# Will this change to a Trainium2 kernel pass its check?

The kernel runs 3 model parts in a row (gpt2xl, stablelm, starcoder3) on the 8 cores of one Trainium2 chip. It is written with Tile and Bass and kept as a source tree under src/, which a build step joins into one file. The check builds it, runs it in the instruction-level simulator with the race detector on, and compares the outputs with a reference. The source before the change passes.

## The change

~~~diff
--- a/src/gpt2xl/front.py
+++ b/src/gpt2xl/front.py
@@ -15,12 +15,11 @@
         w = {"V": loads.heads(m, s, m.wv, "w_v")}
         x.append(loads.x(m, s, 3))
         bv = vectors.of_values(m, s)
+        x.append(loads.x(m, s, 4))
         w["Q"] = loads.heads(m, s, m.wq, "w_q")
-        x.append(loads.x(m, s, 4))
         x.append(loads.x(m, s, 5))
         stage = vectors.of_heads(m, s)
         w["K"] = loads.heads(m, s, m.wk, "w_k")
-        loads.up(m, s)
         vectors.rest(m, s)
         g_a = None
         scaled, centred, turned, xhat_free, leave, used, cols = {}, {}, {}, {}, {}, 0, None
@@ -33,8 +32,6 @@
             elif step[0] == "C":
                 g_a = g_a or consts.turned(m, s, m.stage1, m.cols1, 0, 26, m.bank[4])
                 centred[b] = norm1.centre(m, s, b, scaled[b], xhat_free.get(b - 3))
-                if b == 5:
-                    loads.big(m, s, centred[5])
             elif step[0] == "T":
                 turned[b], xhat_free[b] = norm1.turn(m, s, b, centred[b], g_a)
                 if b == 0:
@@ -49,5 +46,9 @@
                 cols = cols or consts.turned(m, s, m.stage1b, m.cols1, 26, 4, bank, stage)
                 ready = [mark for i in range(3) for mark in turned[3 * b + i]]
                 wt, dst, bias = (m.wq, m.QT, 26) if step[0] == "Q" else (m.wk, m.KTr, 28)
+                if step == "K01":
+                    loads.out(m, s, m.pe.mark(), centred[5])
+                if step == "Q10":
+                    loads.up(m, s, m.pe.mark())
                 qkv.heads(m, s, wt, dst, bias, b, int(step[2]), bank, cols, w[step[0]], *ready)
 
--- a/src/gpt2xl/loads.py
+++ b/src/gpt2xl/loads.py
@@ -6,13 +6,14 @@
 def heads(m, s, dst, name):
     w = m.ins["gpt2xl_" + name]
     return m.stream.load(s, dst, tiled(dst[:, :, 0:192], w[:, bass.ds(m.pid * 192, 192)]) + tiled(dst[:, :, 192:256], w[:, 1536:1600]))
-def up(m, s):
-    m.stream.load(s, m.wup, tiled(m.wup, m.ins["gpt2xl_w_up"]))
-def big(m, s, *x_read):
+def out(m, s, *after):
+    m.stream.load(s, m.wo, tiled(m.wo, m.ins["gpt2xl_w_o"]), *after)
+def up(m, s, *after):
+    m.stream.load(s, m.wup, tiled(m.wup, m.ins["gpt2xl_w_up"]), *after)
+def down(m, s):
     w = m.ins["gpt2xl_w_down"]
     m.stream.load(s, m.wdn, tiled(m.wdn, w[0:768, :]))
     m.stream.load(s, m.wdn6, [(m.wdn6[32 * n:32 * n + 32, :], w[768:800, 400 * n:400 * n + 400]) for n in range(4)])
-    m.stream.load(s, m.wo, tiled(m.wo, m.ins["gpt2xl_w_o"]), *x_read)
 def owned(m, s):
     parts = []
     for b in range(c.BLOCKS):
--- a/src/schedule.py
+++ b/src/schedule.py
@@ -32,6 +32,7 @@
     front.run(m)
     with section(m, "own") as s:
         rows = loads.owned(m, s)
+        loads.down(m, s)
         keys3.load(m, s, m.Kn, "k_past")
         hidden2.weights(m, s)
         constants3.signed_sine(m, s)
~~~

## Review

The diff moves the loads of m.wup, m.wo, m.wdn and m.wdn6 and adds waits on m.pe.mark() to those of m.wo and m.wup; m.wo keeps its wait on centred[5]. This look greps those four tiles and m.stream over src, from the names in the diff: where are they placed in memory, who reads them, and which lines use the stream?

~~~text
$ grep -rnE '\b(wup|wo|wdn|wdn6|stream)\b' src
src/main.py:5:from src.common.stream import Stream
src/main.py:29:        m.stream = Stream(m)
src/starcoder3/enter.py:38:    m.stream.load(s, m.x3own, [(m.x3own, m.x3[:, bass.ds(m.pid * 384, 384)])], whole, reads=(m.x3,))
src/starcoder3/keys.py:6:    return m.stream.load(s, dst, parts, *after)
src/schedule.py:4:from src.common.stream import tiled
src/schedule.py:21:        m.stream.load(s, dst, tiled(dst, m.ins[name]), *after)
src/schedule.py:96:        m.stream.load(s, m.b3w, [(m.b3w[:, a:a + n], wide(name)) for a, name, n in ((0, "b_q", 384), (384, "b_k", 32), (416, "b_v", 32))])
src/schedule.py:97:        m.stream.load(s, m.bo3w, [(m.bo3w, wide("b_o"))])
src/gpt2xl/down.py:8:            nc.tensor.matmul(banks[n].f32[:, 0:size], hid[:, f, at:at + 128], m.wdn[:, f, a:a + size], start=f == 0, stop=False)
src/gpt2xl/down.py:12:        marks.append(m.pe.tick(nc.tensor.matmul(banks[n].f32[:, 0:size], hid[rows, 6, at:at + 128], m.wdn6[rows, :], start=False, stop=True,
src/gpt2xl/down.py:15:    s.last(m.pe, hid, m.wdn, m.wdn6)
src/gpt2xl/project.py:28:        pairs = [(m.mixT[:, k, :], m.wo[:, k, a:a + size]) for k in range(c.KT)]
src/gpt2xl/plan.py:25:    m.wo = p("wo", "A", 0, [128, c.KT, c.D])
src/gpt2xl/plan.py:26:    m.wup = p("wup", "B", 0, [128, c.KT, c.FF])
src/gpt2xl/plan.py:27:    m.wdn = p("wdn", "B", 20800, [128, 6, c.D])
src/gpt2xl/plan.py:28:    m.wdn6 = p("wdn6", "B", 40000, [128, 400])
src/gpt2xl/vectors.py:16:    return m.stream.load(s, m.bv, [(m.bv[:, 0:192], wide(v[bass.ds(m.pid * 192, 192)])), (m.bv[:, 192:256], wide(v[1536:1600]))])
src/gpt2xl/vectors.py:18:    return m.stream.load(s, m.stage1b, heads(m, 0, m.ins["gpt2xl_b_q"]) + heads(m, 1, m.ins["gpt2xl_b_k"]))
src/gpt2xl/vectors.py:24:    m.stream.load(s, m.stage1c, parts)
src/gpt2xl/vectors.py:28:    m.stream.load(s, m.stage2, parts)
src/gpt2xl/vectors.py:30:        m.stream.load(s, dst, [(dst, i["starcoder3_" + name][0:1, :].to_broadcast([72, 64]))])
src/gpt2xl/up.py:10:        w = m.wup[:, :, 128 * f:128 * f + 128] if f < 6 else m.wup6
src/gpt2xl/pads.py:18:    for t in (m.wo, m.wup):
src/gpt2xl/pads.py:20:    s.last(m.pool, m.wo, m.wup)
src/gpt2xl/pads.py:23:    src = m.wup[:, :, 768:800].unsqueeze(2).to_broadcast([128, c.KT, 4, 32])
src/gpt2xl/pads.py:25:    s.last(m.pool, m.wup, m.wup6)
src/gpt2xl/loads.py:2:from src.common.stream import tiled
src/gpt2xl/loads.py:5:    return m.stream.load(s, m.xt[b], [(m.xt[b], m.ins["gpt2xl_x"][128 * b:128 * b + 128, :])], by=by)
src/gpt2xl/loads.py:8:    return m.stream.load(s, dst, tiled(dst[:, :, 0:192], w[:, bass.ds(m.pid * 192, 192)]) + tiled(dst[:, :, 192:256], w[:, 1536:1600]))
src/gpt2xl/loads.py:10:    m.stream.load(s, m.wup, tiled(m.wup, m.ins["gpt2xl_w_up"]))
src/gpt2xl/loads.py:13:    m.stream.load(s, m.wdn, tiled(m.wdn, w[0:768, :]))
src/gpt2xl/loads.py:14:    m.stream.load(s, m.wdn6, [(m.wdn6[32 * n:32 * n + 32, :], w[768:800, 400 * n:400 * n + 400]) for n in range(4)])
src/gpt2xl/loads.py:15:    m.stream.load(s, m.wo, tiled(m.wo, m.ins["gpt2xl_w_o"]), *x_read)
src/gpt2xl/loads.py:21:    return m.stream.load(s, m.xown, parts), m.stream.load(s, m.rowb, [(m.rowb, m.ins["gpt2xl_b_o"][None, :].partition_broadcast(96))])
src/gpt2xl/loads.py:23:    return m.stream.load(s, m.rowd, [(m.rowd, m.ins["gpt2xl_b_down"][None, :].partition_broadcast(96))])
src/stablelm/hidden.py:3:from src.common.stream import tiled
src/stablelm/hidden.py:9:    m.stream.load(s, m.wg, tiled(m.wg, g[:, 0:640]))
src/stablelm/hidden.py:10:    m.stream.load(s, m.wu, tiled(m.wu, u[:, 0:640]))
src/stablelm/hidden.py:11:    m.stream.load(s, m.wgu, tiled(m.wgu[:, :, 0:64], g[:, 640:704]) + tiled(m.wgu[:, :, 64:128], u[:, 640:704]))
~~~

Lines 25 to 28 of src/gpt2xl/plan.py place m.wo in region A at 0 and m.wup, m.wdn, m.wdn6 in region B at 0, 20800 and 40000; readers are in down.py, project.py, up.py and pads.py, and the stream comes from src/common/stream.py. This look reads the whole plan, from those lines: which other tiles share these bytes of A and B?

~~~text
$ cat -n src/gpt2xl/plan.py | sed -n '1,60p'
1	from src.common.arena import F32
2	from src.gpt2xl import config as c
3	def place(m):
4	    p = m.arena.place
5	    m.hT = [p(f"hT{h}", "D", h * 9984, [128, c.KT, c.HALF]) for h in range(2)]
6	    m.h2T = [p(f"h2T{h}", "D", h * 9984, [128, 8, c.KT, 48]) for h in range(2)]
7	    m.recv = [p(f"recv{b}", "D", b * 3200, [128, c.D]) for b in range(c.BLOCKS)]
8	    m.wq, m.wk, m.wv = (p(f"w{n}", "E", 6656 * i, [128, c.KT, 256]) for i, n in enumerate("qkv"))
9	    m.xt = [p(f"xt{b}", "A", 3200 * b, [128, c.D]) for b in range(c.BLOCKS)]
10	    m.xhat = [p(f"centred{i}", "F", 3072 + 3200 * i, [128, c.D]) for i in range(3)]
11	    m.PT = [p(f"PT{i}", "F", 7680 + 4608 * i, [128, 6, c.HALF]) for i in range(2)]
12	    m.mix = [p(f"mix{h}", "F", 16896 + 1536 * h, [128, 3, 256]) for h in range(2)]
13	    m.mixown = p("mixown", "F", 0, [96, 8, 192])
14	    m.mix24 = p("mix24", "F", 3072, [96, 8, 64])
15	    m.mixT = p("mixT", "F", 4096, [128, c.KT, 96])
16	    m.xhat2 = p("xhat2", "F", 7680, [96, c.D])
17	    m.h2own = p("h2own", "F", 10880, [128, 2, c.KT, 48])
18	    m.part = [p(f"part{b}", "F", 3200 * b, [128, c.D]) for b in range(c.BLOCKS)]
19	    m.QT = [p(f"QT{h}", "G", 3072 * h, [128, c.SLOTS, c.HALF]) for h in range(2)]
20	    m.KTr = [p(f"KTr{h}", "G", 6144 + 3072 * h, [128, c.SLOTS, c.HALF]) for h in range(2)]
21	    m.V = p("V", "G", 12288, [128, c.BLOCKS, c.SLOTS, 65])
22	    m.hid = [p(f"hid{h}", "G", 5376 * h, [128, c.FT, c.HALF]) for h in range(2)]
23	    m.y0 = p("y0own", "G", 10752, [96, c.D])
24	    m.xres = p("xres", "H", 0, [96, c.D], F32)
25	    m.wo = p("wo", "A", 0, [128, c.KT, c.D])
26	    m.wup = p("wup", "B", 0, [128, c.KT, c.FF])
27	    m.wdn = p("wdn", "B", 20800, [128, 6, c.D])
28	    m.wdn6 = p("wdn6", "B", 40000, [128, 400])
29	    m.wup6 = p("wup6", "F", 13408, [128, c.KT, 128])
30	    m.xown = p("xown", "D", 0, [96, c.D])
31	    m.rowb = p("rowb", "D", 3200, [96, c.D])
32	    m.rowd = p("rowd", "G", 10752, [96, c.D])
33	    m.stage1 = p("stage1", "H", 0, [26, 128])
34	    m.stage1b = p("stage1b", "H", 256, [4, 128])
35	    m.stage1c = p("stage1c", "H", 512, [33, 128])
36	    m.st = [p(f"st{i}", "K", at, [128, 4, 6], F32) for i, at in enumerate((2304, 2112))]
37	    m.mv = [p(f"mv{i}", "K", at, [128, 4], F32) for i, at in enumerate((2400, 2208))]
38	    m.mx = [p(f"mx{i}", "K", at, [128, 3, 2], F32) for i, at in enumerate((1760, 1824))]
39	    m.negm = p("negm", "K", 2432, [128, c.SLOTS, c.BLOCKS])
40	    m.rinv = [p(f"rinv{i}", "K", at, [128, 3], F32) for i, at in enumerate((2496, 2240))]
41	    m.bv = p("bv", "K", 2528, [128, 256])
~~~

The plan shows m.xt[b] at A 3200*b under m.wo at A 0, and m.xown, m.rowb in D over m.recv and m.hT; it does not show other models' tiles in A or B. src/main.py line 5 names src/common/stream.py. This look reads it: which queue and semaphore does a load use, and how are waits for earlier users of the bytes attached?

~~~text
$ cat -n src/common/stream.py | sed -n '1,60p'
1	from src.common.lines import Line
2	RING = 8
3	class Stream:
4	    def __init__(self, m):
5	        self.m, self.n = m, 0
6	        self.slots = [Line(m, f"load{i}", None, step=16) for i in range(RING)]
7	        m.lines += self.slots
8	    def load(self, s, dst, parts, *after, reads=(), by=None):
9	        slot, line = self.slots[self.n % RING], by or self.m.sp
10	        self.n += 1
11	        if slot.n:
12	            line.wait(slot.mark())
13	        line.wait(*after)
14	        for to, src in parts:
15	            mark = slot.tick(line.e.dma_start(to, src))
16	        s.last(slot, dst, *reads)
17	        return mark
18	def tiled(dst, src):
19	    n, rest = divmod(src.shape[0], 128)
20	    parts = [(dst[:, 0:n, :], src[0:n * 128, :].rearrange("(k p) n -> p k n", p=128))]
21	    return parts + ([(dst[0:rest, n, :], src[n * 128:, :])] if rest else [])
~~~

The plan calls m.arena.place and the diff calls m.pe.mark(), neither of which is defined in the lines seen. This look greps the class and def lines of src/common, starting from those names: in which files and lines are place, mark, tick, last and the waits defined?

~~~text
$ grep -rnE '^class |^ *def |^from|^import' src/common
src/common/flip.py:1:from concourse import mybir
src/common/flip.py:4:def transposes(m, s, src, tiles, banks, split, *ready):
src/common/flip.py:21:def scaled(m, s, flipped, dst, gains, biases, *free, first=None):
src/common/flip.py:37:def copied(m, s, line, dst, ps, mark, bank, *free):
src/common/norm.py:1:from concourse import mybir
src/common/norm.py:4:def stats(m, s, src, chunks, st, mv, ready, again=0):
src/common/norm.py:10:def aggregate(m, s, st, mv, n, mark, again=0):
src/common/norm.py:18:def scales(m, s, mv, eps, mark, bias=True):
src/common/norm.py:29:def centred(m, s, line, out, src, mv, *ready):
src/common/warm.py:1:def keep(m, s, bank, n, *ready):
src/common/arena.py:1:from concourse import mybir
src/common/arena.py:16:class Bank:
src/common/arena.py:17:    def __init__(self, nc, n):
src/common/arena.py:21:class Arena:
src/common/arena.py:22:    def __init__(self, nc):
src/common/arena.py:28:    def place(self, name, zone, at, shape, dtype=BF16):
src/common/gemm.py:1:def chain(m, s, out, bank, pairs, *ready):
src/common/gemm.py:13:def twins(m, s, rows, cols, bank, pairs, *ready):
src/common/lines.py:1:from contextlib import contextmanager
src/common/lines.py:2:class Line:
src/common/lines.py:3:    def __init__(self, m, name, engine, step=1):
src/common/lines.py:6:    def tick(self, inst):
src/common/lines.py:10:    def wait(self, *marks):
src/common/lines.py:16:    def mark(self):
src/common/lines.py:18:    def settle(self):
src/common/lines.py:20:class Section:
src/common/lines.py:21:    def __init__(self, m, serial):
src/common/lines.py:23:    def last(self, line, *tensors):
src/common/lines.py:27:    def fill(self, done):
src/common/lines.py:35:def section(m, name):
src/common/lines.py:43:def make(m):
src/common/stream.py:1:from src.common.lines import Line
src/common/stream.py:3:class Stream:
src/common/stream.py:4:    def __init__(self, m):
src/common/stream.py:8:    def load(self, s, dst, parts, *after, reads=(), by=None):
src/common/stream.py:18:def tiled(dst, src):
src/common/tables.py:1:from src.common.arena import BF16, F32
src/common/tables.py:2:def place(m):
src/common/consts.py:1:from concourse import mybir
src/common/consts.py:2:from src.common.arena import BF16, F32
(55 lines in all)
~~~

In stream.py lines 8 to 17 a load waits on its ring slot's own earlier mark and on the marks in after, issues on m.sp unless by is given, and then registers dst through s.last; no line there looks up other users of the bytes. The def list names src/common/lines.py. This look reads it: what do mark, wait and the section's closing do?

~~~text
$ cat -n src/common/lines.py | sed -n '1,60p'
1	from contextlib import contextmanager
2	class Line:
3	    def __init__(self, m, name, engine, step=1):
4	        self.name, self.e, self.sem, self.step = name, engine, m.tc.alloc_semaphore("line_" + name), step
5	        self.n, self.seen, self.part = 0, {}, None
6	    def tick(self, inst):
7	        inst.then_inc(self.sem, self.step)
8	        self.n += self.step
9	        return self, self.n, self.part
10	    def wait(self, *marks):
11	        for mark in marks:
12	            if mark is None or mark[2] != self.part or self.seen.get(mark[0].name, 0) >= mark[1]:
13	                continue
14	            self.seen[mark[0].name] = mark[1]
15	            self.e.wait_ge(mark[0].sem, mark[1])
16	    def mark(self):
17	        return self, self.n, self.part
18	    def settle(self):
19	        self.wait(self.mark())
20	class Section:
21	    def __init__(self, m, serial):
22	        self.m, self.ends, self.serial = m, {}, serial
23	    def last(self, line, *tensors):
24	        for t in tensors:
25	            name = t.tensor.name
26	            self.ends.setdefault(name, [self.m.arena.whole[name], {}])[1][line.name] = (line, line.n)
27	    def fill(self, done):
28	        for t, by in self.ends.values():
29	            for line, n in by.values():
30	                done.setdefault((line.sem, n), []).append(t)
31	        for line in self.m.lines:
32	            if line.n:
33	                done.setdefault((line.sem, line.n), [])
34	@contextmanager
35	def section(m, name):
36	    done, s = {}, Section(m, m.sections)
37	    m.sections += 1
38	    for line in m.lines:
39	        line.n, line.seen, line.part = 0, {}, s.serial
40	    with m.tc.tile_critical(name=name, done=done):
41	        yield s
42	        s.fill(done)
43	def make(m):
44	    nc = m.nc
45	    m.sections = 0
46	    m.pe, m.act, m.dve, m.pool, m.sp = (
47	        Line(m, n, e) for n, e in (("pe", nc.tensor), ("act", nc.scalar), ("dve", nc.vector), ("pool", nc.gpsimd), ("sp", nc.sync)))
48	    m.lines = [m.pe, m.act, m.dve, m.pool, m.sp]
~~~

lines.py shows that a wait is dropped when the mark is of another section (line 12), that mark returns the count so far issued (line 17), and that sections are Tile criticals (line 40). Hazards so far: m.wo over m.xt still being read, the m.sp order blocking on marks. This look reads the front, the file of the first hunk: in which order do the steps and loads stand?

~~~text
$ cat -n src/gpt2xl/front.py | sed -n '1,60p'
1	from src.common import consts, warm
2	from src.common.lines import section
3	from src.gpt2xl import config as c
4	from src.gpt2xl import loads, norm1, pads, qkv, vectors
5	ORDER = ("S0 S1 C0 S2 T0 C1 S3 T1 V0 C2 S4 T2 v0 V1 C3 S5 T3 v1 V2 C4 Q00 v2 T4 C5 Q01 T5 K00 K01 "
6	         "V3 v3 V4 v4 Q10 V5 v5 Q11 K10 K11").split()
7	def start(m):
8	    m.pid = m.nc.sync.partition_id()
9	    with section(m, "start") as s:
10	        for b in range(3):
11	            loads.x(m, s, b, by=m.act)
12	def run(m):
13	    with section(m, "front") as s:
14	        x = [None] * 3
15	        w = {"V": loads.heads(m, s, m.wv, "w_v")}
16	        x.append(loads.x(m, s, 3))
17	        bv = vectors.of_values(m, s)
18	        w["Q"] = loads.heads(m, s, m.wq, "w_q")
19	        x.append(loads.x(m, s, 4))
20	        x.append(loads.x(m, s, 5))
21	        stage = vectors.of_heads(m, s)
22	        w["K"] = loads.heads(m, s, m.wk, "w_k")
23	        loads.up(m, s)
24	        vectors.rest(m, s)
25	        g_a = None
26	        scaled, centred, turned, xhat_free, leave, used, cols = {}, {}, {}, {}, {}, 0, None
27	        for step in ORDER:
28	            b = int(step[1])
29	            if step[0] == "S":
30	                scaled[b] = norm1.statistics(m, s, b, x[b], centred.get(b - 2))
31	                if b == 5:
32	                    pads.attention(m, s)
33	            elif step[0] == "C":
34	                g_a = g_a or consts.turned(m, s, m.stage1, m.cols1, 0, 26, m.bank[4])
35	                centred[b] = norm1.centre(m, s, b, scaled[b], xhat_free.get(b - 3))
36	                if b == 5:
37	                    loads.big(m, s, centred[5])
38	            elif step[0] == "T":
39	                turned[b], xhat_free[b] = norm1.turn(m, s, b, centred[b], g_a)
40	                if b == 0:
41	                    warm.keep(m, s, m.bank[7], 5)
42	            elif step[0] == "v":
43	                leave[b](bv)
44	            else:
45	                bank, used = m.bank[4 + used % 4], used + 1
46	                if step[0] == "V":
47	                    leave[b] = qkv.values(m, s, b, bank, w["V"], *turned[b])
48	                    continue
49	                cols = cols or consts.turned(m, s, m.stage1b, m.cols1, 26, 4, bank, stage)
50	                ready = [mark for i in range(3) for mark in turned[3 * b + i]]
51	                wt, dst, bias = (m.wq, m.QT, 26) if step[0] == "Q" else (m.wk, m.KTr, 28)
52	                qkv.heads(m, s, wt, dst, bias, b, int(step[2]), bank, cols, w[step[0]], *ready)
~~~

In front.py C5 stands before K01 in ORDER, so centred[5] exists at the new wait, and PE's count there comes from steps already emitted; which lines read m.xt is not shown. This look reads src/gpt2xl/norm1.py, called on lines 30, 35 and 39: which engines read m.xt[b], and does centred[5] with PE's count cover all six?

~~~text
$ cat -n src/gpt2xl/norm1.py | sed -n '1,60p'
1	from src.common import flip, norm
2	from src.gpt2xl import config as c
3	def statistics(m, s, b, loaded, mv_free):
4	    mv = m.mv[b % 2]
5	    return norm.scales(m, s, mv, c.EPS, norm.stats(m, s, m.xt[b], c.CHUNKS, m.st[b % 2], mv, (loaded, mv_free)), bias=False)[0]
6	def centre(m, s, b, scaled, xhat_free):
7	    return norm.centred(m, s, m.dve, m.xhat[b % 3], m.xt[b], m.mv[b % 2], scaled, xhat_free)
8	def columns(m, gain, bias):
9	    return [lambda k, r, at=at: m.cols1[0:r, at + k:at + k + 1] for at in (gain, bias)]
10	def turn(m, s, b, mark, cols):
11	    banks = [m.bank[2 * (b % 2)], m.bank[2 * (b % 2) + 1]]
12	    tiles = [(128 * k, c.krows(k)) for k in range(c.KT)]
13	    ps = flip.transposes(m, s, m.xhat[b % 3], tiles, banks, 8, mark)
14	    gains, biases = columns(m, 0, 13)
15	    at = 128 * (b % 3)
16	    dst = lambda k: m.hT[b // 3][0:c.krows(k), k, at:at + 128]
17	    return flip.scaled(m, s, ps, dst, gains, biases, cols, first=m.act), ps[-1][1]
~~~

The plan puts m.wdn and m.wdn6 in zone B from 20800 to their end and m.wo in zone A, and the load of m.wdn now comes later, in section own. This look greps over src for zones A and B and for the sizes of zones, from plan.py lines 25 to 28: which other tiles are placed in those zones?

~~~text
$ grep -rnE '"[AB]"|ZONES|zone' src
src/starcoder3/plan.py:5:    m.KT3 = p("KT3", "A", 24576, [128, c.PAIRS, c.NJ, 128])
src/starcoder3/plan.py:8:    m.y0odd = p("y0odd", "B", 16896, [64, 1600])
src/starcoder3/plan.py:9:    m.w3 = p("w3", "B", 20800, [128, c.KT, 448])
src/starcoder3/plan.py:22:    m.q3 = p("q3", "B", 0, [24, 448], F32)
src/starcoder3/plan.py:23:    m.q72 = p("q72", "B", 1792, [72, 128], F32)
src/starcoder3/plan.py:24:    m.kn = p("kn", "B", 2304, [3, 256], F32)
src/starcoder3/plan.py:25:    m.vn = p("vn", "B", 3328, [3, 256], F32)
src/starcoder3/plan.py:26:    m.vnb = p("vnb", "B", 4352, [3, 256])
src/starcoder3/plan.py:27:    m.turn = [p(f"turn{i}", "B", 4864 + 512 * i, [72, 128], F32) for i in range(2)]
src/starcoder3/plan.py:29:    m.qr = p("qr", "B", 5888, [72, 128])
src/starcoder3/plan.py:30:    m.kr = p("kr", "B", 6144, [3, 256])
src/starcoder3/plan.py:31:    m.qT3 = p("qT3", "B", 6656, [128, 72])
src/starcoder3/plan.py:32:    m.kT3 = p("kT3", "B", 6816, [128, 2, 3])
src/starcoder3/plan.py:33:    m.mx3 = [p(f"mx3{i}", "B", 6848 + 160 * i, [128, 72]) for i in range(3)]
src/starcoder3/plan.py:34:    m.snb = p("snb", "B", 7328, [3, 72])
src/starcoder3/plan.py:35:    m.diag = p("diag", "B", 7488, [72, 72])
src/starcoder3/plan.py:36:    m.neg72 = p("neg72", "B", 7648, [72, 1], F32)
src/starcoder3/plan.py:37:    m.bo3w = p("bo3w", "B", 7680, [24, 384])
src/common/arena.py:28:    def place(self, name, zone, at, shape, dtype=BF16):
src/common/arena.py:32:        start = ZONE[zone] + at
src/gpt2xl/plan.py:9:    m.xt = [p(f"xt{b}", "A", 3200 * b, [128, c.D]) for b in range(c.BLOCKS)]
src/gpt2xl/plan.py:25:    m.wo = p("wo", "A", 0, [128, c.KT, c.D])
src/gpt2xl/plan.py:26:    m.wup = p("wup", "B", 0, [128, c.KT, c.FF])
src/gpt2xl/plan.py:27:    m.wdn = p("wdn", "B", 20800, [128, 6, c.D])
src/gpt2xl/plan.py:28:    m.wdn6 = p("wdn6", "B", 40000, [128, 400])
src/stablelm/plan.py:8:    m.wd2 = p("wd2", "A", 0, [128, c.FT, c.D])
src/stablelm/plan.py:11:    m.h1T = p("h1T", "B", 0, [128, 16, 256])
src/stablelm/plan.py:13:    m.part2 = [p(f"part2{n}", "B", 8448 + 2048 * n, [128, 1024]) for n in range(2)] + [p("part22", "B", 12544, [128, c.D])]
~~~

norm1.py lines 5 and 7 read m.xt through norm.stats and through norm.centred on m.dve, so centred[5] is a DVE mark; the zone grep shows m.w3 at B 20800 and m.KT3 at A 24576 of starcoder3 beside the moved tiles. This look reads src/schedule.py around the third hunk: in which sections are m.wo, m.wup, m.wdn and m.wdn6 loaded, padded and read?

~~~text
$ cat -n src/schedule.py | sed -n '12,80p'
12	from src.starcoder3 import enter as enter3
13	from src.starcoder3 import keys as keys3
14	from src.starcoder3 import output as output3
15	from src.starcoder3 import project as project3
16	from src.starcoder3 import rotary as rotary3
17	from src.starcoder3 import scores as scores3
18	from src.starcoder3 import values as values3
19	def weights(m, s, names, *after):
20	    for dst, name in names:
21	        m.stream.load(s, dst, tiled(dst, m.ins[name]), *after)
22	def prologue(m):
23	    front.start(m)
24	    vectors.first(m)
25	    consts.make(m)
26	    scratch = m.mixT.rearrange("p k t -> p (k t)")
27	    consts.pick(m, scratch[:, 0:128].rearrange("p (r a) -> p r a", r=8))
28	    constants3.pick8(m, scratch[0:64, 128:192].rearrange("p (r a) -> p r a", r=8))
29	    constants3.make(m)
30	    pads.first(m)
31	def gpt2xl_attention(m):
32	    front.run(m)
33	    with section(m, "own") as s:
34	        rows = loads.owned(m, s)
35	        keys3.load(m, s, m.Kn, "k_past")
36	        hidden2.weights(m, s)
37	        constants3.signed_sine(m, s)
38	        pads.later(m, s)
39	        consts.turned(m, s, m.stage1c, m.cols1, 30, 33, m.bank[6])
40	        staged = consts.turned(m, s, m.stage2, m.cols2, 0, 80, m.bank[7])
41	        project.residual(m, s, staged, rows)
42	def gpt2xl_middle(m, x):
43	    state = ({}, {}, {})
44	    attention.run_a(m, state)
45	    exchanges.scatter_mix(m, x, 0)
46	    attention.run_b(m, state)
47	    exchanges.scatter_mix(m, x, 1)
48	    with section(m, "project") as s:
49	        rowd = loads.bias_down(m, s)
50	        mixT = project.turned(m, s, m.bank[0:2])
51	        pads.repeated(m, s)
52	        mark = project.multiply(m, s, mixT, m.bank[2:6])
53	        ready = norm2.run(m, s, mark, m.bank[6:8] + m.bank[0:2])
54	        norm2.with_bias(m, s, (rowd,), ready)
55	    exchanges.gather_h2(m, x)
56	    with section(m, "keys") as s:
57	        keys3.turn(m, s, m.bank[2:6])
58	    with section(m, "up0") as s:
59	        up.run(m, s, 0, m.bank[0:4], lambda mark: (weights(m, s, [(m.wd2, "stablelm_w_down")], mark), keys3.load(m, s, m.V3, "v_past")))
60	    with section(m, "up1") as s:
61	        up.run(m, s, 1, m.bank[0:4])
62	def block(m, x, b, banks, before=None):
63	    with section(m, f"down{b}") as s:
64	        if before:
65	            before(s)
66	        down.run(m, s, b, banks)
67	    exchanges.scatter_part(m, x, b)
68	def gpt2xl_down(m, x):
69	    low, high = m.bank[0:4], m.bank[4:8]
70	    for b in range(3):
71	        block(m, x, b, (high, low)[b % 2])
72	    centred = {}
73	    def sums(s):
74	        mark = finish.run(m, s, (0, 1), low, c2.STATS, enter2.statistics(m, s))
75	        centred[0] = enter2.centre(m, s, mark)
76	    block(m, x, 3, low, sums)
77	    with section(m, "turn2") as s:
78	        enter2.turn(m, s, centred[0], m.bank[0])
79	    enter2.gather(m, x)
80	    enter3.gather_residual(m, x)
~~~

pads.py lines 18 to 25 of the first grep loop over m.wo and m.wup, take a view of m.wup and register m.wo, m.wup and m.wup6 with m.pool through s.last, and front.py line 32 calls pads.attention after S5. This look reads src/gpt2xl/pads.py: do the pads overlap rows that the moved loads write, and which section copies m.wup6 out of m.wup?

~~~text
$ cat -n src/gpt2xl/pads.py | sed -n '1,40p'
1	from src.gpt2xl import config as c
2	def first(m):
3	    for t in (m.wq, m.wk, m.wv, *m.hT):
4	        m.nc.gpsimd.memset(t[64:128, 12, :], 0.0)
5	def attention(m, s):
6	    g = m.nc.gpsimd
7	    m.pool.settle()
8	    for t in (*m.QT, *m.KTr):
9	        m.pool.tick(g.memset(t[64:128, :, :], 0.0))
10	    m.pool.settle()
11	    for t in m.KTr:
12	        m.pool.tick(g.memset(t[64:65, :, :], 1.0))
13	    m.pool.settle()
14	    m.pool.tick(g.memset(m.V[:, :, :, 64:65], 1.0))
15	    s.last(m.pool, m.V, *m.QT, *m.KTr)
16	def later(m, s):
17	    m.pool.settle()
18	    for t in (m.wo, m.wup):
19	        m.pool.tick(m.nc.gpsimd.memset(t[64:128, 12, :], 0.0))
20	    s.last(m.pool, m.wo, m.wup)
21	def repeated(m, s):
22	    m.pool.settle()
23	    src = m.wup[:, :, 768:800].unsqueeze(2).to_broadcast([128, c.KT, 4, 32])
24	    m.pool.tick(m.nc.gpsimd.tensor_copy(m.wup6.rearrange("p k (g n) -> p k g n", g=4), src))
25	    s.last(m.pool, m.wup, m.wup6)
~~~

pads.py lines 16 to 25 show the pads in section own on rows 64 to 128 of chunk 12 and the copy to m.wup6 in section project, schedule.py lines 33 to 51. Zone bases remain unread, so m.wdn in section own could share bytes with tiles of other zones. This look reads src/common/arena.py, named by the grep at lines 28 to 32: where do zones A and B start and end, and how are overlaps declared to Tile?

~~~text
$ cat -n src/common/arena.py | sed -n '1,50p'
1	from concourse import mybir
2	BF16, F32 = mybir.dt.bfloat16, mybir.dt.float32
3	P = 128
4	SLAB = 212_800
5	ZONE = dict(
6	    A=0,
7	    B=41_600,
8	    C=84_800,
9	    D=129_856,
10	    E=149_824,
11	    F=166_720,
12	    G=186_688,
13	    H=202_112,
14	    K=208_512,
15	)
16	class Bank:
17	    def __init__(self, nc, n):
18	        self.f32 = nc.alloc_psum_tensor(f"bank{n}", [P, 512], F32)[:]
19	        self.bf16 = self.f32.bitcast(BF16)
20	        self.freed = ()
21	class Arena:
22	    def __init__(self, nc):
23	        self.nc = nc
24	        self.base = (nc.sbuf_base + 31) // 32 * 32
25	        self.slab = nc.alloc_sbuf_tensor("slab", [P, SLAB], mybir.dt.uint8)
26	        self.bank = [Bank(nc, n) for n in range(8)]
27	        self.whole = {b.f32.tensor.name: b.f32 for b in self.bank}
28	    def place(self, name, zone, at, shape, dtype=BF16):
29	        size = 4 if dtype == F32 else 2
30	        for n in shape[1:]:
31	            size *= n
32	        start = ZONE[zone] + at
33	        assert start % 32 == 0 and start + size <= SLAB, (name, start, size)
34	        t = self.nc.alloc_sbuf_tensor_at(name, list(shape), dtype, offset=self.base + start)[:]
35	        self.whole[t.tensor.name] = t
36	        return t
~~~

arena.py puts A at 0 and B at 41600, so m.wo (13 chunks of 1600 two-byte values, 41600 bytes by the shape lines if KT is 13) likely ends where B begins; how Tile orders overlapping tiles was not shown. norm1.py lines 5 and 7 call src/common/norm.py. This look reads it: which engine reads m.xt in stats and centred, and does the DVE mark centred[5] follow those reads?

~~~text
$ cat -n src/common/norm.py | sed -n '1,45p'
1	from concourse import mybir
2	ALU = mybir.AluOpType
3	ACT = mybir.ActivationFunctionType
4	def stats(m, s, src, chunks, st, mv, ready, again=0):
5	    nc, n = m.nc, len(chunks)
6	    m.dve.wait(*ready)
7	    for i, (a, size) in enumerate(chunks):
8	        mark = m.dve.tick(nc.vector.bn_stats(st[:, i, :], src[:, a:a + size]))
9	    return aggregate(m, s, st, mv, n, mark, again)
10	def aggregate(m, s, st, mv, n, mark, again=0):
11	    nc = m.nc
12	    m.dve.wait(mark)
13	    if again:
14	        m.dve.wait(m.dve.tick(nc.vector.tensor_copy(st[:, n:n + again, :], st[:, 0:again, :])))
15	    mark = m.dve.tick(nc.vector.bn_aggr(mv[:, 0:2], st[:, 0:n + again, :]))
16	    s.last(m.dve, st, mv)
17	    return mark
18	def scales(m, s, mv, eps, mark, bias=True):
19	    g, lo, n = m.nc.gpsimd, mv.start_partition(), mv.shape[0]
20	    m.dve.wait(mark)
21	    m.pool.wait(m.dve.tick(m.nc.vector.tensor_scalar(mv[:, 1:2], mv[:, 1:2], eps, None, ALU.add)))
22	    root = m.pool.tick(g.tensor_tensor(mv[:, 2:3], mv[:, 1:2], m.minus_half[lo:lo + n, :], ALU.pow))
23	    s.last(m.dve, mv)
24	    if bias:
25	        m.pool.wait(root)
26	        mark = m.pool.tick(g.tensor_scalar(mv[:, 3:4], mv[:, 0:1], mv[:, 2:3], -1.0, ALU.mult, ALU.mult))
27	    s.last(m.pool, mv, m.minus_half)
28	    return root, mark
29	def centred(m, s, line, out, src, mv, *ready):
30	    line.wait(*ready)
31	    if line is m.act:
32	        inst = m.nc.scalar.activation(out, src, ACT.Identity, bias=mv[:, 3:4], scale=mv[:, 2:3])
33	    else:
34	        inst = m.nc.vector.tensor_scalar(out, src, mv[:, 0:1], mv[:, 2:3], ALU.subtract, ALU.mult)
35	    mark = line.tick(inst)
36	    s.last(line, out, src, mv)
37	    return mark
~~~

norm.py lines 6 to 8 and 33 to 36 show both reads of m.xt on DVE, and norm.scales line 28 returns root, so C5's mark follows the stats and centring of all six blocks in ORDER. Not shown: how Tile orders sections on overlapping tiles, and zones of Kn and hidden2.weights. Question for the check: does the changed kernel pass?

## Verdict

1. Change: x4 loads before w_q; wo waits at K01, wup at Q10; wdn and wdn6 move from front to own.
2. wo over xt: plan.py lines 9 and 25 share A 0. Before, centred[5] guarded the load; it still does, plus PE's count. norm.py lines 6-8 and 33-35 read xt on DVE; C5 follows S0 to S5 and C0 to C4 in ORDER. Closed.
3. Blocked m.sp: C5 precedes K01, and PE's mark is the count already emitted (lines.py 16-17). Loads needed by Q and K stand ahead of both waits. stream.py 11-12 waits for earlier loads of the slot. Closed on printed lines.
4. Counts: each slot's next load waits for its previous full count, so changed ring positions mix no increments. Closed for the section; lines.py 38-39 restart the Python counts in each section, and how the semaphores follow is unread.
5. wdn later: it lies at B 20800, wdn6 at B 40000. Its printed readers are in down.py, run from the down sections after own. Printed B tiles of starcoder3 and stablelm were not traced to section; Kn and hidden2 zones were not printed. Likely safe.
6. Pads: pads.py 16-19 writes rows 64-128 of chunk 12 in own; tiled writes the lower rows there. wup6 copies wup in project, two or more sections after front; Tile's ordering through done is unread, thus open but likely.
7. The weightiest risk, wo over xt, comes out ordered.

Forecast: passes.

## The check

~~~text
tile_stack_gpt2xl_stablelm_starcoder3.py: 43 modules, 1492 lines
Relative error of output 0 in the simulator: 3.959e-03
Relative error of output 1 in the simulator: 5.572e-03
Relative error of output 2 in the simulator: 6.179e-03
1 passed
~~~

## What the pass rests on

The check printed "1 passed", so the answer to the last question is yes. m.wo lies over m.xt at A 0, and its load at K01 carries m.pe.mark() and centred[5]. norm1.py line 13 passes the centring mark to flip.transposes. This look reads src/common/flip.py: does PE wait on that mark before T5's transposes, so that either mark alone covers the reads?

~~~text
$ cat -n src/common/flip.py | sed -n '1,36p'
1	from concourse import mybir
2	ALU = mybir.AluOpType
3	ACT = mybir.ActivationFunctionType
4	def transposes(m, s, src, tiles, banks, split, *ready):
5	    n, lo, out = src.shape[0], src.start_partition(), []
6	    m.pe.wait(*ready)
7	    for i, (a, r) in enumerate(tiles):
8	        bank, at = (banks[0], i) if i < split else (banks[1], i - split)
9	        if not at:
10	            m.pe.wait(*bank.freed)
11	        ps = bank.bf16[0:r, at * n:(at + 1) * n]
12	        inst = m.nc.tensor.transpose(ps, src[:, a:a + r], m.ident[lo:lo + n, lo:lo + n])
13	        out.append([ps, None, bank])
14	        if i + 1 in (split, len(tiles)):
15	            mark = m.pe.tick(inst)
16	            s.last(m.pe, bank.f32)
17	            for o in out:
18	                o[1] = o[1] or mark
19	    s.last(m.pe, src, m.ident)
20	    return out
21	def scaled(m, s, flipped, dst, gains, biases, *free, first=None):
22	    first, marks = first or m.dve, {}
23	    other = m.act if first is m.dve else m.dve
24	    for k, (ps, mark, bank) in enumerate(flipped):
25	        r, out = ps.shape[0], dst(k)
26	        line = first if bank is flipped[0][2] else other
27	        line.wait(mark, *free)
28	        if line is m.dve:
29	            inst = m.nc.vector.tensor_scalar(out, ps, gains(k, r), biases(k, r), ALU.mult, ALU.add)
30	        else:
31	            inst = m.nc.scalar.activation(out, ps, ACT.Identity, bias=biases(k, r), scale=gains(k, r))
32	        if k + 1 == len(flipped) or flipped[k + 1][2] is not bank:
33	            marks[line.name] = line.tick(inst)
34	            bank.freed = (marks[line.name],)
35	            s.last(line, bank.f32, out, gains(k, r), biases(k, r))
36	    return tuple(marks.values())
~~~

A load waits on its ring slot's earlier mark (stream.py lines 11 to 12), and vectors.rest stands between w_k and the step loop in front.py. This look reads src/gpt2xl/vectors.py, whose loads the first grep printed at lines 16 to 30: how many loads stand ahead of m.wo, and which earlier load must then be complete by its slot alone?

~~~text
$ cat -n src/gpt2xl/vectors.py | sed -n '1,35p'
1	from concourse import bass
2	from src.common.consts import rows
3	from src.gpt2xl import config as c
4	def first(m):
5	    m.nc.vector.memset(m.stage1, 0.0)
6	    m.nc.vector.memset(m.stage1c, 0.0)
7	    for n, name in enumerate(("g_a", "b_a")):
8	        rows(m.nc.scalar, m.stage1, m.ins["gpt2xl_" + name], 13 * n, c.D)
9	def heads(m, name, v):
10	    at = 2 * name
11	    own = lambda lo, n: v[bass.ds(m.pid * 192 + lo, n)][None, :]
12	    return [(m.stage1b[at:at + 1, :], own(0, 128)), (m.stage1b[at + 1:at + 2, 0:64], own(128, 64)), (m.stage1b[at + 1:at + 2, 64:128], v[1536:1600][None, :])]
13	def of_values(m, s):
14	    v = m.ins["gpt2xl_b_v"]
15	    wide = lambda ap: ap[None, :].partition_broadcast(128)
16	    return m.stream.load(s, m.bv, [(m.bv[:, 0:192], wide(v[bass.ds(m.pid * 192, 192)])), (m.bv[:, 192:256], wide(v[1536:1600]))])
17	def of_heads(m, s):
18	    return m.stream.load(s, m.stage1b, heads(m, 0, m.ins["gpt2xl_b_q"]) + heads(m, 1, m.ins["gpt2xl_b_k"]))
19	def rest(m, s):
20	    i, parts = m.ins, []
21	    for name, at, n in (("g_m", 0, c.D), ("b_m", 13, c.D), ("b_up", 26, c.FF)):
22	        parts += row_parts(m.stage1c, i["gpt2xl_" + name], at, n)
23	    parts[-1:] = [(m.stage1c[32:33, a:a + 32], i["gpt2xl_b_up"][768:800][None, :]) for a in range(0, 128, 32)]
24	    m.stream.load(s, m.stage1c, parts)
25	    parts = []
26	    for name, at, n in (("stablelm_g_m", 0, 2048), ("stablelm_b_m", 16, 2048), ("starcoder3_g_a", 32, 3072), ("starcoder3_b_a", 56, 3072)):
27	        parts += row_parts(m.stage2, i[name], at, n)
28	    m.stream.load(s, m.stage2, parts)
29	    for dst, name in ((m.cosb, "cos"), (m.sinb, "sin")):
30	        m.stream.load(s, dst, [(dst, i["starcoder3_" + name][0:1, :].to_broadcast([72, 64]))])
31	def row_parts(stage, v, at, n):
32	    full = n // 128
33	    parts = [(stage[at:at + full, :], v[0:full * 128].rearrange("(r c) -> r c", c=128))]
34	    if n % 128:
35	        parts.append((stage[at + full:at + full + 1, 0:n % 128], v[full * 128:n][None, :]))
~~~

flip.py line 6 shows PE waiting on the passed mark, and ORDER has T5 before K01, so m.pe.mark() there already covers centred[5]; both marks must go. Twelve loads of section front precede m.wo, vectors.rest included, so its ring slot waits for the fifth, w_q, while x5 is the sixth. Question for the check: does the unguarded m.wo load collide with x5 or the DVE reads?

The marks m.pe.mark() and centred[5] hold the load of m.wo until DVE has read all of m.xt, which lies under it at A 0 (plan.py lines 9 and 25). Either suffices, since PE waits for centred[5] in T5 before K01. Without both, m.sp issues m.wo after the loads ahead, with its ring slot waiting only as far as w_q. Nothing then orders its writes against the x5 load or the DVE statistics and centring, so the race detector should likely report a RaceCondition on m.wo and m.xt.

~~~diff
--- a/src/gpt2xl/front.py
+++ b/src/gpt2xl/front.py
@@ -47,7 +47,7 @@
                 ready = [mark for i in range(3) for mark in turned[3 * b + i]]
                 wt, dst, bias = (m.wq, m.QT, 26) if step[0] == "Q" else (m.wk, m.KTr, 28)
                 if step == "K01":
-                    loads.out(m, s, m.pe.mark(), centred[5])
+                    loads.out(m, s)
                 if step == "Q10":
                     loads.up(m, s, m.pe.mark())
                 qkv.heads(m, s, wt, dst, bias, b, int(step[2]), bank, cols, w[step[0]], *ready)
~~~

Data race: the run likely stops with a RaceCondition between the DMA write of m.wo and the x5 load or a DVE read of m.xt; a conflicting read report is the less likely form.

~~~text
tile_stack_gpt2xl_stablelm_starcoder3.py: 43 modules, 1492 lines
E   concourse.bass_interp.WorkerRaceCondition: Worker process crashed during simulation: 1 (exit code 1), 2 (exit code 1), 3 (exit code 1), 4 (exit code 1), 5 (exit code 1), 6 (exit code 1), 7 (exit code 1), 8 (exit code 1)
E   Worker 1 raised bass_rust.RaceCondition: Single-core race (core 0)
E   WRITE(timed_kernel/wo_151) without proper synchronization with prior op READ(timed_kernel/xt0_118) which is DVE instruction #20, but this WRITE is only synchronized with DVE instructions through #2. The current op is SDMA packets on HWDGE queue of SP (qSPDynamicHW) engines 0,1,2,3,4,5,6,7,8,9,10,11,12,13,14,15 (#38 on engine 0).
E   Prior Instruction I-362 : DVE TensorScalarPtr wait:S[DVE_88]>=6 out=[dt.bfloat16@timed_kernel/centred0_124_set:[[1600, 128], [1, 1600]]] in=[dt.bfloat16@timed_kernel/xt0_118_set:[[1600, 128], [1, 1600]], dt.float32@timed_kernel/mv0_164_set:[[4, 128], [1, 1]], dt.float32@timed_kernel/mv0_164_set+2:[[4, 128], [1, 1]]] op0=AluOpType.subtract reverse0=False op1=AluOpType.mult reverse1=False apply_transpose=False is_tensor_scalar_addr=False is_scalar_tensor_tensor=False is_tensor_tensor_scan=False negate_second_output=False  update:S[line_dve]++1 layer=timed_kernel
E   Current Instruction I-718 :  SP DMACopy wait:S[line_load7]>=64 out=[dt.bfloat16@timed_kernel/wo_151_set:[[20800, 128], [1600, 12], [1, 1600]]] in=[dt.bfloat16@gpt2xl_w_o_set:[[1600, 128], [204800, 12], [1, 1600]]] queue=qSPDynamicHW mode=Copy oob_is_err=True cce_op=AluOpType.bypass single_packet=False ant_dge_precooked=True  update:S[line_load7]+=16 layer=timed_kernel
E   Prior READ AP: PhysicalAccessPattern(ap=[[1600, 128], [1, 1600]], offset=0, dtype=dt.bfloat16, dynamic_ap_info=None, memref='timed_kernel/xt0_118', memsetref='timed_kernel/xt0_118_set', shape_register=None, bass_ap=None)
E   Current WRITE AP: PhysicalAccessPattern(ap=[[20800, 128], [1600, 12], [1, 1600]], offset=0, dtype=dt.bfloat16, dynamic_ap_info=None, memref='timed_kernel/wo_151', memsetref='timed_kernel/wo_151_set', shape_register=None, bass_ap=None)
E   Shadow view of prior READ:8
E   Shadow view of current WRITE:444
E   Prior Instruction Traceback:
E     File "test_sim_stack_gpt2xl_stablelm_starcoder3.py", line 1161, in test_tile_stack_gpt2xl_stablelm_starcoder3
E       _rtest()
E     File "test_sim_stack_gpt2xl_stablelm_starcoder3.py", line 867, in test_tile_stack_gpt2xl_stablelm_starcoder3
E       _ret = tile_stack_gpt2xl_stablelm_starcoder3_kernel(tc, ins, outs)
E     File "src/main.py:30, in tile_stack_gpt2xl_stablelm_starcoder3_kernel
E       schedule__run(m)
E     File "src/schedule.py:161, in schedule__run
E       schedule__gpt2xl_attention(m)
E     File "src/schedule.py:32, in schedule__gpt2xl_attention
E       gpt2xl_front__run(m)
E     File "src/gpt2xl/front.py:34, in gpt2xl_front__run
E       centred[b] = gpt2xl_norm1__centre(m, s, b, scaled[b], xhat_free.get(b - 3))
E     File "src/gpt2xl/norm1.py:7, in gpt2xl_norm1__centre
E       return common_norm__centred(m, s, m.dve, m.xhat[b % 3], m.xt[b], m.mv[b % 2], scaled, xhat_free)
E     File "src/common/norm.py:34, in common_norm__centred
E       inst = m.nc.vector.tensor_scalar(out, src, mv[:, 0:1], mv[:, 2:3], common_norm__ALU.subtract, common_norm__ALU.mult)
E   Current Instruction Traceback:
E     File "test_sim_stack_gpt2xl_stablelm_starcoder3.py", line 1161, in test_tile_stack_gpt2xl_stablelm_starcoder3
E       _rtest()
E     File "test_sim_stack_gpt2xl_stablelm_starcoder3.py", line 867, in test_tile_stack_gpt2xl_stablelm_starcoder3
E       _ret = tile_stack_gpt2xl_stablelm_starcoder3_kernel(tc, ins, outs)
E     File "src/main.py:30, in tile_stack_gpt2xl_stablelm_starcoder3_kernel
E       schedule__run(m)
E     File "src/schedule.py:161, in schedule__run
E       schedule__gpt2xl_attention(m)
E     File "src/schedule.py:32, in schedule__gpt2xl_attention
E       gpt2xl_front__run(m)
E     File "src/gpt2xl/front.py:50, in gpt2xl_front__run
E       gpt2xl_loads__out(m, s)
E     File "src/gpt2xl/loads.py:10, in gpt2xl_loads__out
...
E     File "src/common/stream.py:15, in load
E       mark = slot.tick(line.e.dma_start(to, src))
E   caused by RuntimeError: in instruction I-718: OpDebugInfo(OpDebugInfoData { op_name: None, tensorizer_id: None, filename: Some("tile_stack_gpt2xl_stablelm_starcoder3.py"), lineno: Some(104), bass_funcname: Some("common_stream__Stream.load"), kernel_name: Some("test_tile_stack_gpt2xl_stablelm_starcoder3:timed_kernel"), 
E   (The other workers' errors are in this exception's `raised`, and on stderr.)
1 failed
~~~

## Why

In src/gpt2xl/plan.py m.wo starts at A 0 and m.xt[b] at A 3200*b, so loading m.wo overwrites m.xt. DVE reads m.xt for statistics and centring (src/common/norm.py), and C5 is the last of those steps in ORDER. At K01 the load waits for centred[5] and for PE's count, which includes T5's transposes, themselves behind centred[5]. With both marks removed, the run failed with RaceCondition: the m.wo write against DVE's centring read of xt0, the DMA's printed wait being line_load7, its ring slot. That run does not separate the two marks, and no run isolates the moves of m.wup, m.wdn, m.wdn6 and x4. Here, loading m.wo over m.xt held where the load waited for centred[5], and failed where it waited for neither that mark nor PE's count.

Read before the verdict: src/gpt2xl/plan.py:1-60, src/common/stream.py:1-60, src/common/lines.py:1-60, src/gpt2xl/front.py:1-60, src/gpt2xl/norm1.py:1-60, src/schedule.py:12-80, src/gpt2xl/pads.py:1-40, src/common/arena.py:1-50, src/common/norm.py:1-45.
